# Will this change to a Trainium2 kernel pass its check?

The kernel runs 3 model parts in a row (unet, rnnt, qwen05) on the 8 cores of one Trainium2 chip. It is written with Tile and Bass and kept as a source tree under src/, which a build step joins into one file. The check builds it, runs it in the instruction-level simulator with the race detector on, and compares the outputs with a reference. The source before the change passes.

## The change

~~~diff
--- a/src/qwen05/config.py
+++ b/src/qwen05/config.py
@@ -11,6 +11,7 @@
 EPS = 1e-6
 FILL = 14
 STEP_FILL = (2, 1)
+WARM = (3, 8, 4, 4)
 ROW, MIX, PART, LANES = 0, 1, 2, 4
 OUT = 8
 FIRST = 640
--- a/src/qwen05/layer.py
+++ b/src/qwen05/layer.py
@@ -1,4 +1,6 @@
+from src.common import fill
 from src.common.order import Table, joined
+from src.qwen05 import config as cf
 from src.qwen05.down import Down
 from src.qwen05.fold import Fold
 from src.qwen05.heads import Heads
@@ -11,21 +13,27 @@
 def run(k, p, weights, during):
     a, b = p.halves
     during(0, "start")
+    def warm(w, count):
+        fill.run(k, k.arena.pairs[0], w.v, count)
     for i, w in enumerate(weights):
         if i == 0:
             joined(k, Project(k, p, a, w), Heads(k, p, a, w, behind=True))
             during(i, "project a")
         else:
+            warm(w, cf.WARM[0])
             joined(k, Project(k, p, a, w))
             during(i, "project a")
             joined(k, Fold(k, p, b), Heads(k, p, a, w, Norm(k, p, b, 2, BANK)))
+            warm(w, cf.WARM[1])
         joined(k, Project(k, p, b, w))
         during(i, "project b")
         joined(k, Mixed(k, a, w), Heads(k, p, b, w, Norm(k, p, a, 2 * i + 1, BANK)))
         k.table("Silu")
+        warm(w, cf.WARM[2])
         joined(k, Up(k, p, a, w, FIRST))
         during(i, "up a")
         joined(k, Mixed(k, b, w), Up(k, p, a, w, LAST, Norm(k, p, b, 2 * i + 1, BANK)), Down(k, a, w))
+        warm(w, cf.WARM[3])
         joined(k, Up(k, p, b, w, FIRST))
         during(i, "up b")
         joined(k, Fold(k, p, a, last=i == 1), Up(k, p, b, w, LAST, None if i else Norm(k, p, a, 2, BANK)), Table(k, "Exp"), Down(k, b, w))
~~~

## Review

The change adds calls of fill.run with k.arena.pairs[0] and w.v in layer.py, with counts from WARM. Where are fill, pairs, FILL and STEP_FILL defined and used in src?

~~~text
$ grep -rnE 'fill|FILL|pairs' src
src/qwen05/down.py:8:        k, h, psum = self.k, self.h, [self.k.arena.pairs[n] for n in PAIRS]
src/qwen05/down.py:15:            ps = k.arena.pairs[PAIRS[i]]
src/qwen05/config.py:12:FILL = 14
src/qwen05/config.py:13:STEP_FILL = (2, 1)
src/qwen05/tables.py:19:        s.pool.up(g.affine_select(out=p.mask[:], in_=p.mask[:], pattern=[[-1, 128]], compare_op=ALU.is_ge, fill=cf.MASKED, base=0, channel_multiplier=1))
src/qwen05/project.py:21:        nc, v, pairs, at = k.nc, k.nc.vector, k.arena.pairs, slice(h.g * cf.HALF, (h.g + 1) * cf.HALF)
src/qwen05/project.py:22:        qk, swapped, vt = pairs[3], pairs[2], k.arena.banks(2)
src/qwen05/up.py:13:        pairs = [k.arena.pairs[n] for n in set(PAIRS[self.tiles])]
src/qwen05/up.py:14:        parts = dict(pe=[w.gate, w.up, h.ht, *pairs], act=[*pairs, *p.sg], dve=[*pairs, *p.sg, h.hid])
src/qwen05/up.py:22:            (lo, n), ps, sg = cf.HT[at], k.arena.pairs[PAIRS[at]], p.sg[at % 2]
src/qwen05/heads.py:34:        scores = [k.arena.pairs[x][:, b : b + 1, :] for x in (0, 3) for b in range(2)]
src/qwen05/heads.py:35:        fill = (self.w.v[:].rearrange("p t c -> p (t c)"), *cf.STEP_FILL)
src/qwen05/heads.py:37:        done = attend.run(k, s, self.items(), p.p, p.pt, h.soft, p.mask[:], scores, (4, 5), (2, 0), 0, 3, by_act, fill, beside)
src/schedule.py:1:from src.common import fill
src/schedule.py:36:            fill.run(k, k.arena.pairs[2], r.w_in, qwen_config.FILL)
src/common/arena.py:40:        self.pairs = {n // 2: self.psum[n] for n in (0, 4, 6)}
src/common/consts.py:15:        g.affine_select(out=self.ident32[:], in_=self.ident32[:], pattern=[[-1, 128]], compare_op=ALU.is_equal, fill=0.0, base=0, channel_multiplier=1)
src/common/consts.py:19:        g.affine_select(out=wide, in_=wide, pattern=[[-20, 4], [0, 20]], compare_op=ALU.is_ge, fill=0.0, base=0, channel_multiplier=1)
src/common/consts.py:20:        g.affine_select(out=wide, in_=wide, pattern=[[20, 4], [0, 20]], compare_op=ALU.is_ge, fill=0.0, base=19, channel_multiplier=-1)
src/common/attend.py:14:def run(k, s, items, p, pt, soft, mask, scores, turns, outs, at, lag, by_act=lambda n: n % 3 != 1, fill=None, beside=lambda s, step, late: None):
src/common/attend.py:45:            for _ in range(fill[1] if fill and n == 0 else 0):
src/common/attend.py:46:                nc.tensor.matmul(banks(turns[1]), lhsT=k.c.ident[:], rhs=fill[0][:, 0:512], start=True, stop=True)
src/common/attend.py:60:            for _ in range(fill[2] if fill and n else 0):
src/common/attend.py:61:                nc.tensor.matmul(banks(outs[n % 2])[:, 64:512], lhsT=k.c.ident[:], rhs=fill[0][:, 0:448], start=True, stop=True)
src/rnnt/down.py:4:    pair = k.arena.pairs[0]
src/rnnt/down.py:7:    nc, pair = k.nc, k.arena.pairs[0]
src/rnnt/config.py:12:FILL = 8
src/rnnt/layer.py:1:from src.common import fill
src/rnnt/layer.py:22:        fill.emit(k, k.arena.banks(6), p.w_in, cf.FILL)
src/rnnt/project.py:7:    pair = k.arena.pairs[0]
src/rnnt/project.py:10:    v, pair = k.nc.vector, k.arena.pairs[0]
src/unet/config.py:9:FILL = (5, 0, 4)
src/unet/layer.py:7:    pairs = k.arena.pairs
src/unet/layer.py:10:    conv.run(k, p.w1, p.every[0], pairs[0])
src/unet/layer.py:12:    norms.second(k, p, pairs[0], lambda: during("norm2"))
src/unet/layer.py:13:    conv.run(k, p.w2, p.every[1], pairs[3])
src/unet/layer.py:15:    norms.third(k, p, pairs[3])
src/unet/project.py:18:    nc, v, pairs, every = k.nc, k.nc.vector, k.arena.pairs, p.every[0]
src/unet/project.py:25:        for w, pair in ((p.wqk, pairs[0]), (p.wk2, pairs[3])):
src/unet/project.py:28:                if pair is pairs[0] and t == b == 0:
(55 lines in all)
~~~

The lines showed that src/schedule.py line 36 and src/rnnt/layer.py line 22 use fill, and that common/arena.py line 40 builds pairs from psum. Which file holds run and emit, and what do they issue?

~~~text
$ grep -rnE '.*' src/common/fill.py
1:from src.common import order
2:from src.common.arena import F32
3:def emit(k, bank, w, count):
4:    names = "abc"[: len(w.shape) - 1]
5:    cols = w[:].rearrange(f"p {' '.join(names)} -> p ({' '.join(names)})")
6:    ident = k.c.ident32 if w.dtype == F32 else k.c.ident
7:    for _ in range(count):
8:        mm = k.nc.tensor.matmul(bank, lhsT=ident[:], rhs=cols[:, 0:512], start=True, stop=True)
9:    return mm
10:def run(k, pair, w, count):
11:    with order.section(k, pe=[w, k.c.ident32 if w.dtype == F32 else k.c.ident, pair]) as s:
12:        s.pe.up(emit(k, pair[:, 0, :], w, count))
~~~

The lines showed arena.pairs built at line 40 of src/common/arena.py from psum keys 0, 4 and 6. How does the arena allocate these PSUM tiles, what does banks return, and which banks does pairs[0] cover?

~~~text
$ cat -n src/common/arena.py | sed -n '1,75p'
1	from concourse import mybir
2	F32, BF16 = mybir.dt.float32, mybir.dt.bfloat16
3	BYTES = {F32: 4, BF16: 2}
4	BANK = 512
5	KB = 1024
6	SIZE = 207 * KB + 512
7	REGIONS = {
8	    "consts": (0, 1.75),
9	    "tables": (1.75, 12.5),
10	    "unet weights": (12.5, 27.5),
11	    "rnnt rows": (12.5, 15.25),
12	    "qwen first": (15.25, 22.5),
13	    "rnnt weights": (27.5, 109),
14	    "unet gathers": (54, 62),
15	    "unet convs": (62, 68.5),
16	    "qwen weights 1": (27.5, 70.5),
17	    "qwen half 0": (70.75, 97.75),
18	    "qwen shared": (97.75, 109),
19	    "qwen half 1": (109, 141.5),
20	    "unet work": (109, 145.5),
21	    "rnnt work": (109, 141.5),
22	    "rnnt vectors": (145.5, 151.5),
23	    "rnnt state": (165.5, 166.25),
24	    "rnnt out": (22.5, 27.5),
25	    "unet slots": (151.75, 161.75),
26	    "qwen weights 0": (162, 205),
27	    "zeros": (162, 164),
28	    "unet more": (164, 165.5),
29	    "angles": (205, 207.5),
30	    "unet out": (205, 206.25),
31	    "qwen slots": (162, 190),
32	}
33	class Arena:
34	    def __init__(self, tc):
35	        self.nc = tc.nc
36	        self.slab = self.nc.alloc_sbuf_tensor("arena", [128, SIZE], mybir.dt.uint8)
37	        self.base = self.nc.sbuf_base - SIZE
38	        sizes = {0: 2, 2: 1, 3: 1, 4: 2, 6: 2}
39	        self.psum = {n: self.nc.alloc_psum_tensor(f"banks{n}", [128, count, BANK], F32) for n, count in sizes.items()}
40	        self.pairs = {n // 2: self.psum[n] for n in (0, 4, 6)}
41	    def banks(self, n):
42	        return self.psum[n][:, 0, :] if n in self.psum else self.psum[n - 1][:, 1, :]
43	    def over(self, *banks):
44	        return [t for n, t in self.psum.items() if not banks or {n, n + t.shape[1] - 1} & set(banks)]
45	    def region(self, name):
46	        return Region(self, *(int(kb * KB) for kb in REGIONS[name]))
47	class Region:
48	    def __init__(self, arena, at, end):
49	        self.arena, self.at, self.end = arena, at, end
50	    def __call__(self, name, shape, dtype):
51	        size = BYTES[dtype]
52	        for n in shape[1:]:
53	            size *= n
54	        at, self.at = self.at, self.at + -(-size // 32) * 32
55	        assert at % 32 == 0 and self.at <= self.end, (name, self.at / KB, self.end / KB)
56	        return self.arena.nc.alloc_sbuf_tensor_at(name, list(shape), dtype, offset=self.arena.base + at)
~~~

fill.run writes bank 0 through pairs[0] under order.section with parts only for pe, and the diff of layer.py shows the four added places. How do section, joined and up work?

~~~text
$ grep -rnE '.*' src/common/order.py
1:from contextlib import contextmanager
2:class Line:
3:    def __init__(self, tc, engine, name):
4:        self.engine, self.sem, self.n = engine, tc.alloc_semaphore(name), 0
5:    def up(self, inst):
6:        inst.then_inc(self.sem, 1)
7:        self.n += 1
8:        return self.n
9:    def wait(self, other, n):
10:        if n > 0:
11:            self.engine.wait_ge(other.sem, n)
12:    def own(self):
13:        self.wait(self, self.n)
14:class Lines:
15:    def __init__(self, tc):
16:        nc = tc.nc
17:        self.pe, self.act, self.dve = Line(tc, nc.tensor, "pe"), Line(tc, nc.scalar, "act"), Line(tc, nc.vector, "dve")
18:        self.pool = Line(tc, nc.gpsimd, "pool")
19:        self.early = []
20:    def finished(self, line, n, *tensors):
21:        self.early.append((line, n, tensors))
22:@contextmanager
23:def section(k, **uses):
24:    done, lines = {}, k.lines
25:    lines.early = []
26:    for name in uses:
27:        getattr(lines, name).n = 0
28:    with k.tc.tile_critical(done=done):
29:        yield lines
30:        for line, n, tensors in [(getattr(lines, e), getattr(lines, e).n, t) for e, t in uses.items()] + lines.early:
31:            done.setdefault((line.sem, n), []).extend(t[:] for t in tensors)
32:def joined(k, *stages):
33:    uses = {}
34:    for stage in stages:
35:        for line, tensors in stage.uses().items():
36:            uses[line] = uses.get(line, []) + tensors
37:    with section(k, **uses) as s:
38:        for stage in stages:
39:            stage.emit(s)
40:    for stage in stages:
(53 lines in all)
~~~

Bank 0 is the destination of the added matmuls, and Fold follows some of them in layer.py. Which tiles does Fold read, and does it read or write banks 0 and 1?

~~~text
$ grep -rnE '.*' src/qwen05/fold.py
1:from src.common import order
2:from src.qwen05 import config as cf
3:class Fold(order.Stage):
4:    def __init__(self, k, p, h, last=False):
5:        self.k, self.p, self.h, self.last = k, p, h, last
6:    def uses(self):
7:        h = self.h
8:        return dict(pe=[self.p.fold, *h.parts, h.bank]) | (dict(dve=[h.bank], act=[h.bank]) if self.last else {})
9:    def emit(self, s):
10:        k, h = self.k, self.h
11:        cols = [slice(b * cf.WIDE, (b + 1) * cf.WIDE) for b in range(2)]
12:        for i in range(2):
13:            for b in range(2):
14:                mm = k.nc.tensor.matmul(h.x[b], lhsT=self.p.fold[:, i, :], rhs=h.parts[i][:, cols[b]], start=False, stop=True, skip_group_check=True)
15:                if self.last and i == b == 0:
16:                    k.stream.open(mm)
17:        s.pe.up(mm)
18:        if self.last:
19:            for b, (line, copy) in enumerate(((s.dve, k.nc.vector.tensor_copy), (s.act, k.nc.scalar.copy))):
20:                line.wait(s.pe, s.pe.n)
21:                s.finished(line, line.up(copy(h.h[:, cols[b]], h.x[b])), h.h)
22:    def send(self):
23:        if self.last:
24:            self.k.x.gather([(self.h.lane + cf.ROW, self.h.slots[:], self.h.h[:])], "R t c -> S t R c")
~~~

down.py of qwen05 picks its pairs by PAIRS. Which pairs does Down write in qwen05, in which order, and does its result stay in PSUM past its own section?

~~~text
$ grep -rnE '.*' src/qwen05/down.py
1:from src.common import order
2:from src.qwen05 import config as cf
3:PAIRS = (3, 2)
4:class Down(order.Stage):
5:    def __init__(self, k, h, w):
6:        self.k, self.h, self.w = k, h, w
7:    def uses(self):
8:        k, h, psum = self.k, self.h, [self.k.arena.pairs[n] for n in PAIRS]
9:        return dict(pe=[h.hid, self.w.down, *psum], act=psum, dve=psum)
10:    def emit(self, s):
11:        k, h, w = self.k, self.h, self.w
12:        cols = [slice(b * cf.WIDE, (b + 1) * cf.WIDE) for b in range(2)]
13:        last = len(cf.HT) - 1
14:        for i in range(2):
15:            ps = k.arena.pairs[PAIRS[i]]
16:            parts = [(b, m) for b in range(2) for m in range(last)] + [(b, last) for b in range(2)] if i == 0 else [(b, m) for b in range(2) for m in range(last + 1)]
17:            for b, m in parts:
18:                n = cf.HT[m][1]
19:                if i == b == 0 and m in h.made:
20:                    s.pe.wait(s.dve, h.made[m])
21:                mm = k.nc.tensor.matmul(ps[:, b, 0 : cf.WIDE], lhsT=h.hid[0:n, m, i * 128 : i * 128 + 128], rhs=w.down[0:n, m, cols[b]], start=m == 0, stop=m == last)
22:                if i == b == m == 0:
23:                    k.stream.open(mm)
24:                if m == last:
25:                    line, copy = ((s.act, k.nc.scalar.copy), (s.dve, k.nc.vector.tensor_copy))[b]
26:                    line.wait(s.pe, s.pe.up(mm))
27:                    s.finished(line, line.up(copy(h.part[i][:, cols[b]], ps[:, b, 0 : cf.WIDE])), h.part[i])
28:    def send(self):
29:        h = self.h
30:        for i in range(2):
31:            self.k.x.scatter([(h.lane + cf.PART + i, h.parts[i][:], h.part[i][:])], "R (S s) c -> S (R s) c")
~~~

layer.py places one added fill before Up for half a and one before Up for half b. Which pairs does Up use, and on which semaphore or section does it wait?

~~~text
$ grep -rnE '.*' src/qwen05/up.py
1:from concourse import mybir
2:from src.common import matmul
3:from src.common import order
4:from src.qwen05 import config as cf
5:from src.qwen05.project import by_core, by_token
6:ACTF = mybir.ActivationFunctionType
7:PAIRS = (2, 0, 3, 2, 0)
8:class Up(order.Stage):
9:    def __init__(self, k, p, h, w, tiles, norm=None):
10:        self.k, self.p, self.h, self.w, self.tiles, self.norm = k, p, h, w, tiles, norm
11:    def uses(self):
12:        k, p, h, w = self.k, self.p, self.h, self.w
13:        pairs = [k.arena.pairs[n] for n in set(PAIRS[self.tiles])]
14:        parts = dict(pe=[w.gate, w.up, h.ht, *pairs], act=[*pairs, *p.sg], dve=[*pairs, *p.sg, h.hid])
15:        for line, tensors in (self.norm.uses() if self.norm else {}).items():
16:            parts[line] = parts.get(line, []) + tensors
17:        return parts
18:    def emit(self, s):
19:        k, p, h, w, norm = self.k, self.p, self.h, self.w, self.norm
20:        h.made = {}
21:        for m, at in enumerate(range(5)[self.tiles]):
22:            (lo, n), ps, sg = cf.HT[at], k.arena.pairs[PAIRS[at]], p.sg[at % 2]
23:            if norm and m == 0:
24:                norm.step(s, 0)
25:            made = []
26:            for b, wt in enumerate((w.gate, w.up)):
27:                terms = ((wt[:, t, lo : lo + n], h.ht[:, :, t, :]) for t in range(cf.KT))
28:                made.append(s.pe.up(matmul.accumulate(k, ps[0:n, b, 0 : cf.HALF], terms, gate=m == b == 0)))
29:                if norm and m == 1 and b == 0:
30:                    norm.step(s, 2)
31:            if m >= 2:
32:                s.act.wait(s.dve, h.made[at - 2])
33:            s.act.wait(s.pe, made[0])
34:            silu = s.act.up(k.nc.scalar.activation(out=sg[0:n, :], in_=ps[0:n, 0, 0 : cf.HALF], func=ACTF.Silu))
35:            if norm and m == 0:
36:                norm.step(s, 1)
37:            s.dve.wait(s.pe, made[1])
38:            s.dve.wait(s.act, silu)
39:            h.made[at] = s.dve.up(k.nc.vector.tensor_mul(by_token(h.hid[0:n, at, :]), by_core(sg[0:n, :]), by_core(ps[0:n, 1, 0 : cf.HALF])))
40:    def send(self):
(42 lines in all)
~~~

layer.py runs Heads before two of the added fills, and heads.py line 34 takes scores from pairs 0 and 3. Which PSUM tiles does Heads read and write, and with which parts?

~~~text
$ grep -rnE '.*' src/qwen05/heads.py
1:from src.common import attend
2:from src.common import order
3:from src.qwen05 import config as cf
4:class Heads(order.Stage):
5:    def __init__(self, k, p, h, w, norm=None, behind=False):
6:        self.k, self.p, self.h, self.w, self.norm, self.behind = k, p, h, w, norm, behind
7:    def items(self):
8:        p, h, out = self.p, self.h, []
9:        for n in range(4):
10:            j, t = n % 2, h.tiles[1 - n // 2]
11:            rows, own = slice(j * cf.HEAD, (j + 1) * cf.HEAD), 128 * (t % 2 + 1)
12:            keys = [(0, cf.HALF * f.g, f.k[rows, :]) for f in p.halves[: h.g]] + [(0, cf.HALF * h.g, h.k[rows, 0:own])]
13:            values = [p.halves[r // 2].v[:, r % 2, rows] for r in range(t + 1)]
14:            q = h.q[rows, t % 2 * 128 : t % 2 * 128 + 128]
15:            out.append(attend.Item(q=q, keys=keys, shape=(1, 128 * (t + 1)), masked=True, values=values, bias=p.bv[:, self.w.layer, rows], out=h.mix[t % 2][:, rows]))
16:        return out
17:    def uses(self):
18:        k, p, h = self.k, self.p, self.h
19:        psum, known = k.arena.over(0, 2, 4, 6), [x for f in p.halves[: h.g + 1] for x in (f.k, f.v)]
20:        parts = dict(pe=[h.q, self.w.v, *known, p.mask, k.c.ident, *p.p, *p.pt, *psum], act=[*psum, h.soft, *p.p, *p.pt], dve=[*psum, h.soft, *p.pt, p.bv])
21:        for line, tensors in (self.norm.uses() if self.norm else {}).items():
22:            parts[line] = parts.get(line, []) + tensors
23:        return parts
24:    def emit(self, s):
25:        k, p, h, norm = self.k, self.p, self.h, self.norm
26:        for line, n in h.ready if self.behind else ():
27:            s.pe.wait(line, n)
28:        steps = {(0, False): 1, (1, True): 2} if norm else {}
29:        if norm:
30:            norm.step(s, 0)
31:        def beside(s, step, late):
32:            if (step, late) in steps:
33:                norm.step(s, steps[step, late])
34:        scores = [k.arena.pairs[x][:, b : b + 1, :] for x in (0, 3) for b in range(2)]
35:        fill = (self.w.v[:].rearrange("p t c -> p (t c)"), *cf.STEP_FILL)
36:        by_act = (lambda n: n % 2 == 1) if norm else (lambda n: n > 1)
37:        done = attend.run(k, s, self.items(), p.p, p.pt, h.soft, p.mask[:], scores, (4, 5), (2, 0), 0, 3, by_act, fill, beside)
38:        for t in range(2):
39:            s.finished(s.dve, done[3 - 2 * t], h.mix[t])
40:    def send(self):
(44 lines in all)
~~~

schedule.py line 36 already runs fill.run for qwen with pairs[2]. What does during issue between the sections on the tensor engine or in bank 0?

~~~text
$ grep -rnE '.*' src/schedule.py
1:from src.common import fill
2:from src.common.kernel import Kernel
3:from src.qwen05 import config as qwen_config
4:from src.qwen05 import layer as qwen_layer
5:from src.qwen05 import load as qwen_load
6:from src.qwen05 import norm as qwen_norm
7:from src.qwen05 import plan as qwen_plan
8:from src.qwen05 import tables as qwen_tables
9:from src.rnnt import layer as rnnt_layer
10:from src.rnnt import load as rnnt_load
11:from src.rnnt import plan as rnnt_plan
12:from src.unet import layer as unet_layer
13:from src.unet import load as unet_load
14:from src.unet import plan as unet_plan
15:def run(tc, ins, outs):
16:    k = Kernel(tc, ins, outs)
17:    u, r, q = unet_plan.Plan(k), rnnt_plan.Plan(k), qwen_plan.Plan(k)
18:    w = [qwen_plan.Weights(k, i) for i in range(2)]
19:    send, beside = k.stream.send, k.stream.beside
20:    def in_unet(stage):
21:        if stage == "conv1":
22:            send(unet_load.second(k, u) + rnnt_load.w_in(k, r, 0, 3) + qwen_load.mixed(k, w[0], 0, 0))
23:            beside(rnnt_load.first(k, r) + qwen_load.vectors(k, q))
24:            qwen_tables.fixed(k, q)
25:        elif stage == "norm2":
26:            qwen_tables.vectors(k, q)
27:            qwen_tables.angles(k, q)
28:            rnnt_layer.prepare(k, r)
29:        elif stage == "conv2":
30:            send(rnnt_load.w_in(k, r, 3, 5) + qwen_load.mixed(k, w[0], 0, 1))
31:            beside(unet_load.third(k, u))
32:        elif stage == "heads":
33:            send(unet_load.fourth(k, u) + rnnt_load.second(k, r) + rnnt_load.third(k, r))
34:    def in_qwen(i, stage):
35:        if stage == "start":
36:            fill.run(k, k.arena.pairs[2], r.w_in, qwen_config.FILL)
37:        elif i == 0 and stage == "project a":
38:            send(qwen_load.up(k, w[0], 0)[:1])
39:        elif i == 0 and stage == "project b":
40:            send(qwen_load.up(k, w[0], 0)[1:] + qwen_load.down(k, w[0], 0))
(67 lines in all)
~~~

Fold accumulates into h.x with start=False, so h.bank must not be bank 0. Where do the halves, h.bank, w.v and the other weights lie in SBUF and PSUM?

~~~text
$ grep -rnE '.*' src/qwen05/plan.py
1:from src.common.arena import BF16, F32
2:from src.qwen05 import config as cf
3:class Weights:
4:    def __init__(self, k, i):
5:        put = k.arena.region(f"qwen weights {i}")
6:        self.layer = i
7:        self.q, self.k, self.v = (put(f"q{i}_w{n}", [128, 7, 128], BF16) for n in "qkv")
8:        self.o = put(f"q{i}_wo", [128, 7, cf.C], BF16)
9:        self.gate, self.up = put(f"q{i}_wg", [128, 7, cf.HID], BF16), put(f"q{i}_wu", [128, 7, cf.HID], BF16)
10:        self.down = put(f"q{i}_wd", [128, 5, cf.C], BF16)
11:class Half:
12:    def __init__(self, k, put, first, shared, slots, g):
13:        self.g, self.tiles, self.lane = g, (2 * g, 2 * g + 1), cf.LANES * g
14:        name = lambda n: f"q{'ab'[g]}_{n}"
15:        [self.bank], at = k.arena.over(cf.X), 2 * cf.ROWS * g
16:        self.span, self.rows = slice(at, at + 2 * cf.ROWS), [slice(at + cf.ROWS * b, at + cf.ROWS * (b + 1)) for b in range(2)]
17:        self.both, self.x = k.arena.banks(cf.X)[self.span, 0 : cf.WIDE], [k.arena.banks(cf.X)[x, 0 : cf.WIDE] for x in self.rows]
18:        self.h, self.cols = put(name("h"), [cf.ROWS, cf.C], BF16), put(name("cols"), [128, cf.KT, cf.ROWS], BF16)
19:        self.sq, self.norm = put(name("sq"), [128, cf.WIDE], BF16), put(name("norm"), [128, 4], F32)
20:        self.ht = first(name("ht"), [128, 8, cf.KT, cf.ROWS], BF16)
21:        self.raw = [put(name(f"raw{i}"), [128, cf.HALF], BF16) for i in range(2)]
22:        self.t1 = [put(name(f"t1{i}"), [128, cf.HALF], BF16) for i in range(2)]
23:        self.t2 = [put(name(f"t2{i}"), [128, cf.HALF], BF16) for i in range(2)]
24:        self.q, self.k = put(name("q"), [128, cf.HALF], BF16), put(name("k"), [128, cf.HALF], BF16)
25:        self.vt, self.v = put(name("vt"), [128, cf.HALF], BF16), put(name("v"), [128, 2, 128], BF16)
26:        self.soft = put(name("soft"), [128, 4, 4], F32)
27:        self.mix = [put(name(f"mix{t}"), [128, 128], BF16) for t in range(2)]
28:        self.mixes, self.mixt = shared(name("mixes"), [cf.ROWS, 8, 128], BF16), put(name("mixt"), [128, 7, cf.ROWS], BF16)
29:        self.hid = put(name("hid"), [128, 5, cf.HALF], BF16)
30:        self.part = [put(name(f"part{t}"), [128, cf.C], BF16) for t in range(2)]
31:        self.parts = [shared(name(f"parts{t}"), [128, cf.C], BF16) for t in range(2)]
32:        self.slots = slots(name("slots"), [cf.ROWS, 8, cf.C], BF16)
33:        self.shared = [self.ht, self.mixes, *self.parts, self.slots]
34:class Plan:
35:    def __init__(self, k):
36:        put = k.arena.region("tables")
37:        self.mask, self.perm = put("q_mask", [128, 128], BF16), put("q_perm", [128, 128], BF16)
38:        self.same, self.fold = put("q_same", [128, 16], F32), put("q_fold", [128, 2, cf.ROWS], BF16)
39:        self.cos, self.sin = put("q_cos", [128, cf.T], BF16), put("q_sin", [128, cf.T], BF16)
40:        self.bv = put("q_bv", [128, 2, 128], BF16)
(55 lines in all)
~~~

w0.v starts at 165.5 KB, inside the qwen slots region from 162 KB. Half takes bank from arena.over(cf.X), and the value of X was not in the lines printed so far. Which bank does X name, and what are WIDE and the row counts?

~~~text
$ grep -rnE '.*' src/qwen05/config.py
1:T = 512
2:C = 896
3:KT = 7
4:HALF = 256
5:ROWS = 32
6:WIDE = 448
7:HEAD = 64
8:HEADS = 7
9:HID = 608
10:HT = ((0, 128), (128, 128), (256, 128), (384, 128), (512, 96))
11:EPS = 1e-6
12:FILL = 14
13:STEP_FILL = (2, 1)
14:ROW, MIX, PART, LANES = 0, 1, 2, 4
15:OUT = 8
16:FIRST = 640
17:X = 3
18:MASKED = -(2.0**100)
~~~

The lines placed X in bank 3, so h.bank is apart from bank 0. Heads passes scores from pairs 0 and 3 through attend.run and takes its finished counts from done. What does attend write in bank 0, which engine reads it last, and do the done counts cover that read?

~~~text
$ cat -n src/common/attend.py | sed -n '1,75p'
1	from typing import NamedTuple
2	from concourse import mybir
3	from src.common import matmul
4	from src.common import turn
5	ALU, ACTF, AX = mybir.AluOpType, mybir.ActivationFunctionType, mybir.AxisListType
6	class Item(NamedTuple):
7	    q: object
8	    keys: list
9	    shape: tuple
10	    masked: bool
11	    values: list
12	    bias: object
13	    out: object
14	def run(k, s, items, p, pt, soft, mask, scores, turns, outs, at, lag, by_act=lambda n: n % 3 != 1, fill=None, beside=lambda s, step, late: None):
15	    nc, banks = k.nc, k.arena.banks
16	    total = len(items)
17	    scored, peaks, exps, turned, copied, inverse, mixed, done = ([None] * total for _ in range(8))
18	    for step in range(total + lag + 1):
19	        n = step
20	        if n < total:
21	            it, ps, rows = items[n], scores[n % len(scores)], items[n].q.shape[1]
22	            (count, width), w = it.shape, soft[0:rows, n, :]
23	            view = ps[0:rows, 0:count, 0:width]
24	            for x, (b, first, keys) in enumerate(it.keys):
25	                more = it.masked and x == len(it.keys) - 1
26	                mm = nc.tensor.matmul(ps[0:rows, b, first : first + keys.shape[1]], lhsT=it.q, rhs=keys, start=True, stop=not more)
27	            if it.masked:
28	                mm = nc.tensor.matmul(ps[:, 0, width - 128 : width], lhsT=k.c.ident[:], rhs=mask, start=False, stop=True)
29	            scored[n] = s.pe.up(mm)
30	            s.dve.wait(s.pe, scored[n])
31	            peaks[n] = s.dve.up(nc.vector.tensor_reduce(out=w[:, 0:1], in_=view, axis=AX.XY, op=ALU.max, negate=True))
32	            beside(s, step, False)
33	            s.act.wait(s.dve, peaks[n])
34	            if n >= len(p):
35	                s.act.wait(s.pe, turned[n - len(p)])
36	            out = p[n % len(p)][0:rows, 0 : width * count].rearrange("p (b c) -> p b c", c=width)
37	            exps[n] = s.act.up(nc.scalar.activation(out=out, in_=view, func=ACTF.Exp, bias=w[:, 0:1], scale=1.0, accum_out=w[:, 1:2]))
38	        beside(s, step, True)
39	        n = step - lag
40	        if 0 <= n < total:
41	            it, bank, rows = items[n], banks(turns[n % 2]), items[n].q.shape[1]
42	            tiles, w = len(it.values), soft[0:rows, n, :]
43	            if n >= 2 and turns == outs:
44	                s.pe.wait(s.dve, done[n - 2])
45	            for _ in range(fill[1] if fill and n == 0 else 0):
46	                nc.tensor.matmul(banks(turns[1]), lhsT=k.c.ident[:], rhs=fill[0][:, 0:512], start=True, stop=True)
47	            s.pe.wait(s.act, exps[n])
48	            turned[n] = s.pe.up(turn.blocks(k, bank, [p[n % len(p)][0:rows, r * 128 : r * 128 + 128] for r in range(tiles)], rows))
49	            s.dve.wait(s.act, exps[n])
50	            inverse[n] = s.dve.up(nc.vector.reciprocal(w[:, 2:3], w[:, 1:2]))
51	            line, copy = (s.act, nc.scalar.copy) if by_act(n) else (s.dve, nc.vector.tensor_copy)
52	            line.wait(s.pe, turned[n])
53	            copied[n] = line, line.up(copy(pt[n % 2][:, 0 : tiles * rows], turn.view(bank, 128, tiles * rows)))
54	        n = step - lag - 1
55	        if n >= 0:
56	            it, rows = items[n], items[n].q.shape[1]
57	            ps, w = banks(outs[n % 2])[0:rows, at : at + 64], soft[0:rows, n, :]
58	            if n >= 2 and turns != outs:
59	                s.pe.wait(s.dve, done[n - 2])
60	            for _ in range(fill[2] if fill and n else 0):
61	                nc.tensor.matmul(banks(outs[n % 2])[:, 64:512], lhsT=k.c.ident[:], rhs=fill[0][:, 0:448], start=True, stop=True)
62	            s.pe.wait(*copied[n])
63	            mixed[n] = s.pe.up(matmul.accumulate(k, ps, ((pt[n % 2][:, r * rows : r * rows + rows], v) for r, v in enumerate(it.values))))
64	            s.dve.wait(s.pe, mixed[n])
65	            s.dve.wait(s.dve, inverse[n])
66	            done[n] = s.dve.up(nc.vector.scalar_tensor_tensor(out=it.out, in0=ps, scalar=w[:, 2:3], in1=it.bias, op0=ALU.mult, op1=ALU.add))
67	    return done
~~~

The slots over w0.v rest on data flow: the last Fold needs parts from Down on each core, behind the fills. Does the changed kernel pass the check?

## Verdict

1. The change adds tensor-engine sections that multiply w.v into bank 0 (pairs[0]); WARM gives 3, 8, 4 and 4 matmuls. No result is read.
2. Bank 0: h.x lies in bank 3 (config.py line 17). Heads and Up list the tile for pe, act and dve at final counts (heads.py 20, up.py 14), and fill.py 11 lists it for pe, so attend.py 66 and the Silu and multiply reads in Up finish first. Later users start with start=True (attend.py 26), likely also in matmul.accumulate.
3. Counts: order.py restarts at 0. One increment follows the last matmul.
4. Slots of half a (from 162 KB) cover w0.v (165.5 KB). Remote writes come with the last Fold in layer 1, which reads parts scattered by Down. Down follows the layer 0 fills on the tensor engine, so data flow orders the overwrite; this risk weighs most and likely closes.
5. Likely outcome: it passes.

Forecast: passes.

## The check

~~~text
tile_stack_unet_rnnt_qwen05.py: 47 modules, 1561 lines
Relative error of output 0 in the simulator: 2.671e-03
Relative error of output 1 in the simulator: 3.643e-03
Relative error of output 2 in the simulator: 4.241e-03
1 passed
~~~

## What the pass rests on

The check passed, so bank 0 was ordered. heads.py line 20 lists that tile for dve, and at the second fill of layer 1 Fold does not add such a listing. Does the new fill depend on that listing?

The dve listing of the bank 0 tile in heads.py line 20 makes the second fill of layer 1 wait for the vector read at attend.py line 66, which takes the last head's output from bank 0. Without it the tile counts as finished at the pe and act values. The fill then likely starts right behind the last value matmul and overwrites bank 0 while the vector engine still reads it. The kernel should fail with a data race from the race detector.

~~~diff
--- a/src/qwen05/heads.py
+++ b/src/qwen05/heads.py
@@ -17,7 +17,7 @@
     def uses(self):
         k, p, h = self.k, self.p, self.h
         psum, known = k.arena.over(0, 2, 4, 6), [x for f in p.halves[: h.g + 1] for x in (f.k, f.v)]
-        parts = dict(pe=[h.q, self.w.v, *known, p.mask, k.c.ident, *p.p, *p.pt, *psum], act=[*psum, h.soft, *p.p, *p.pt], dve=[*psum, h.soft, *p.pt, p.bv])
+        parts = dict(pe=[h.q, self.w.v, *known, p.mask, k.c.ident, *p.p, *p.pt, *psum], act=[*psum, h.soft, *p.p, *p.pt], dve=[*psum[1:], h.soft, *p.pt, p.bv])
         for line, tensors in (self.norm.uses() if self.norm else {}).items():
             parts[line] = parts.get(line, []) + tensors
         return parts
~~~

Data race: the build should succeed, and the simulator should stop with a RaceCondition on PSUM bank 0, likely between the fill matmul of fill.py line 8 and the vector read of attend.py line 66.

~~~text
tile_stack_unet_rnnt_qwen05.py: 47 modules, 1561 lines
E   concourse.bass_interp.WorkerRaceCondition: Worker process crashed during simulation: 2 (exit code 1), 3 (exit code 1), 4 (exit code 1), 5 (exit code 1), 6 (exit code 1), 7 (exit code 1), 8 (exit code 1)
E   Worker 2 raised bass_rust.PsumBankConflict: PSUM bank conflict (core 1): DVE READ(banks0) and the earlier PE WRITE(banks0) both use PSUM bank 0, partitions 0-31, and nothing orders them: the earlier instruction is PE instruction #1426 and engine DVE is only synchronized with PE instructions through #1425. Two engines may not access one 2048-byte PSUM bank within the same 32-partition quadrant at the same time, reads included and whether or not their bytes overlap (here partitions 0-127 on PE and 0-127 on DVE): the bank is one single-ported RAM per partition and the hardware does not arbitrate. On trn2 the NEFF runs to completion and NRT reports TRAINIUM_NC_ERROR_TYPE_PSUM_COLLISION (NRT_EXEC_COMPLETED_WITH_ERR, code 1004), a colliding read can return corrupted data and a colliding Activation or DVE write is mostly dropped; measured for every pairing of a PE write, an Activation read or write and a DVE read or write in one block, clean across quadrants and across banks. Order the two with a semaphore wait, or put them on different banks. (neuron-cc's scheduler fences such pairs, i
E   Prior Instruction I-3172 :  PE Matmult wait:S[pe]>=180 out=[dt.float32@banks0_set:[[1024, 128], [1, 512]]] in=[dt.bfloat16@timed_kernel/q1_wv_291_set:[[896, 128], [1, 512]], dt.bfloat16@timed_kernel/ident_95_set:[[128, 128], [1, 128]]] start_tensor_calc=True stop_tensor_calc=True tile_size=(128, 128) tile_position=(0, 0)  layer=timed_kernel
E   Current Instruction I-3156 : DVE TensorScalarPtr wait:S[dve]>=250 out=[dt.bfloat16@timed_kernel/qa_mix0_242_set+64:[[128, 128], [1, 64]]] in=[dt.float32@banks0_set:[[1024, 128], [1, 64]], dt.float32@timed_kernel/qa_soft_241_set+14:[[16, 128], [1, 1]], dt.bfloat16@timed_kernel/q_bv_211_set+192:[[256, 128], [1, 64]]] op0=AluOpType.mult reverse0=False op1=AluOpType.add reverse1=False apply_transpose=False is_tensor_scalar_addr=False is_scalar_tensor_tensor=True is_tensor_tensor_scan=False negate_second_output=False  update:S[dve]++1 layer=timed_kernel
E   Prior WRITE AP: PhysicalAccessPattern(ap=[[1024, 128], [1, 512]], offset=0, dtype=dt.float32, dynamic_ap_info=None, memref='banks0', memsetref='banks0_set', shape_register=None, bass_ap=None)
E   Current READ AP: PhysicalAccessPattern(ap=[[1024, 128], [1, 64]], offset=0, dtype=dt.float32, dynamic_ap_info=None, memref='banks0', memsetref='banks0_set', shape_register=None, bass_ap=None)
E   Prior Instruction Traceback:
E     File "test_sim_stack_unet_rnnt_qwen05.py", line 1161, in test_tile_stack_unet_rnnt_qwen05
E       _rtest()
E     File "test_sim_stack_unet_rnnt_qwen05.py", line 867, in test_tile_stack_unet_rnnt_qwen05
E       _ret = tile_stack_unet_rnnt_qwen05_kernel(tc, ins, outs)
E     File "src/main.py:6, in tile_stack_unet_rnnt_qwen05_kernel
E       schedule__run(tc, ins, outs)
E     File "src/schedule.py:64, in schedule__run
E       qwen05_layer__run(k, q, w, in_qwen)
E     File "src/qwen05/layer.py:27, in qwen05_layer__run
E       warm(w, qwen05_config__WARM[1])
E     File "src/qwen05/layer.py:17, in warm
E       common_fill__run(k, k.arena.pairs[0], w.v, count)
E     File "src/common/fill.py:12, in common_fill__run
E       s.pe.up(common_fill__emit(k, pair[:, 0, :], w, count))
E     File "src/common/fill.py:8, in common_fill__emit
E       mm = k.nc.tensor.matmul(bank, lhsT=ident[:], rhs=cols[:, 0:512], start=True, stop=True)
E   Current Instruction Traceback:
E     File "test_sim_stack_unet_rnnt_qwen05.py", line 1161, in test_tile_stack_unet_rnnt_qwen05
E       _rtest()
E     File "test_sim_stack_unet_rnnt_qwen05.py", line 867, in test_tile_stack_unet_rnnt_qwen05
E       _ret = tile_stack_unet_rnnt_qwen05_kernel(tc, ins, outs)
E     File "src/main.py:6, in tile_stack_unet_rnnt_qwen05_kernel
E       schedule__run(tc, ins, outs)
E     File "src/schedule.py:64, in schedule__run
E       qwen05_layer__run(k, q, w, in_qwen)
E     File "src/qwen05/layer.py:26, in qwen05_layer__run
E       common_order__joined(k, qwen05_fold__Fold(k, p, b), qwen05_heads__Heads(k, p, a, w, qwen05_norm__Norm(k, p, b, 2, qwen05_layer__BANK)))
E     File "src/common/order.py:39, in common_order__joined
E       stage.emit(s)
E     File "src/qwen05/heads.py:37, in emit
E       done = common_attend__run(k, s, self.items(), p.p, p.pt, h.soft, p.mask[:], scores, (4, 5), (2, 0), 0, 3, by_act, fill, beside)
E     File "src/common/attend.py:66, in common_attend__run
E       done[n] = s.dve.up(nc.vector.scalar_tensor_tensor(out=it.out, in0=ps, scalar=w[:, 2:3], in1=it.bias, op0=common_attend__ALU.mult, op1=common_attend__ALU.add))
E   (The other workers' errors are in this exception's `raised`, and on stderr.)
1 failed
~~~

## Why

The fill behind Heads of half a in layer 1 (WARM[1]) writes bank 0, from which the vector engine takes the output of the last attend item at attend.py line 66. Line 20 of heads.py lists that tile for dve as well as pe and act, and with this listing the changed kernel passed. With `psum[1:]` in the dve list and nothing else changed, the run ended in WorkerRaceCondition: worker 2 raised PsumBankConflict, with the fill matmul of fill.py line 8 and that read unordered on banks0. The runs do not isolate what orders the fills at the other three places, or the later slot writes over w0.v. In these runs, the kernels whose Heads section listed the bank 0 tile for dve passed, and the one that left it out, with a fill into that bank right behind, failed.

Read before the verdict: src/common/arena.py:1-75, src/common/attend.py:1-75.
